# Will this change to a Trainium2 kernel pass its check?

The kernel runs 3 model parts in a row (ditxl, bertb, codegen350) on the 8 cores of one Trainium2 chip. It is written with Tile and Bass and kept as a source tree under src/, which a build step joins into one file. The check builds it, runs it in the instruction-level simulator with the race detector on, and compares the outputs with a reference. The source before the change passes.

## The change

~~~diff
--- a/src/codegen350/ff.py
+++ b/src/codegen350/ff.py
@@ -1,13 +1,13 @@
 from src.common import exchange
 from src.common.kernel import ACT
 from src.codegen350 import config as c
-from src.common.stream import landed
+from src.codegen350.load import COUNTS
 HID, SHARE, SUM = 3, (4, 5), 6
 def up(k, first, last_chunk):
     t, s, pe = k.t, k.s, k.pe
     ps = k.bank(HID)[:, : 4 * c.B].rearrange("p (m b) -> p m b", m=4)
     if first == 0:
-        landed(k, pe, "c_wup")
+        pe.wait_ge(s.late_u, COUNTS["late_u"])
     for m in range(first, last_chunk):
         for j in range(c.KC):
             last = pe.matmul(ps[:, m, :], t.c_wup[:, j, 128 * m : 128 * m + 128], t.c_hT[:, j, :], start=j == 0, stop=j == c.KC - 1)
--- a/src/codegen350/load.py
+++ b/src/codegen350/load.py
@@ -9,16 +9,19 @@
     return tile[:], src.rearrange("b h (p two) e -> (h p) b (two e)", two=2)
 def keys(k, i):
     issue(k, f"c_k{i}", piece(k, "k_past", i, (k.t.c_k0, k.t.c_k1, k.t.c_k2, k.t.c_k3)[i]))
+COUNTS = {"late_q": 48, "late_u": 32, "late_f": 16 * (2 + 2), "late_v": 64}
+def late(k, sem, dmas):
+    for dst, src in dmas:
+        k.sp.dma_start(dst, src).then_inc(sem, 16)
 def qkv(k):
-    issue(k, "c_wqkv", *[(k.t.c_wqkv[:, i], k.ins["codegen350_w_" + n].rearrange("(k p) n -> p k n", p=128)) for i, n in enumerate("qkv")])
-def up(k, depth):
-    issue(k, "c_wup", *parts(k.t.c_wup, k.ins["codegen350_w_up"].rearrange("(k p) n -> p k n", p=128), 1), depth=depth)
-def down(k, depth):
-    issue(k, "c_wdn", *parts(k.t.c_wdn, k.ins["codegen350_w_down"].rearrange("(k p) n -> p k n", p=128), 1), depth=depth)
-def values(k, i, depth):
-    dst, src = piece(k, "v_past", i, (k.t.c_v0, k.t.c_v1, k.t.c_v2, k.t.c_v3)[i])
-    issue(k, f"c_v{i}", *parts(dst, src, 4), depth=depth)
-def out(k, depth):
+    late(k, k.s.late_q, [(k.t.c_wqkv[:, i], k.ins["codegen350_w_" + n].rearrange("(k p) n -> p k n", p=128)) for i, n in enumerate("qkv")])
+def ff(k, i):
+    dst, name = ((k.t.c_wup, "w_up"), (k.t.c_wdn, "w_down"))[i]
+    late(k, (k.s.late_u, k.s.late_f)[i], parts(dst, k.ins["codegen350_" + name].rearrange("(k p) n -> p k n", p=128), dst.shape[1] // 2))
+def values(k, i):
+    late(k, k.s.late_v, [piece(k, "v_past", i, (k.t.c_v0, k.t.c_v1, k.t.c_v2, k.t.c_v3)[i])])
+def out(k):
     src = k.ins["codegen350_w_o"].rearrange("(h e) n -> e h n", h=2)
-    issue(k, "c_wo", *[(k.t.c_wo[64 * i : 64 * i + 64], src) for i in range(2)], depth=depth)
+    for i in range(2):
+        late(k, k.s.late_f, [(k.t.c_wo[64 * i : 64 * i + 64], src)])
 
--- a/src/codegen350/qkv.py
+++ b/src/codegen350/qkv.py
@@ -2,7 +2,7 @@
 from src.common.kernel import ALU
 from src.common.norm_t import Norm, affine, center, mean_pe, scaled, variance
 from src.codegen350 import config as c
-from src.common.stream import landed
+from src.codegen350.load import COUNTS
 BANKS = {"q": 4, "k": 6, "v": 7, "qr": 0, "kr": 6}
 STATS = (0, 4)
 def hand_over(k):
@@ -31,7 +31,7 @@
     for i, n in enumerate("qkv"):
         ps = k.bank(BANKS[n])[:, : c.B]
         if i == 0:
-            landed(k, pe, "c_wqkv")
+            pe.wait_ge(s.late_q, COUNTS["late_q"])
         for j in range(c.KC):
             if i == 0:
                 pe.wait_ge(s.cl_dve, 5 + j)
--- a/src/common/sems.py
+++ b/src/common/sems.py
@@ -1,6 +1,6 @@
 from src.common.stream import NAMES as STREAM
 COMMON = (
-    "su_pool su_fix enda got0 got1 end end2 sent sent_m1 sent_m2 sent_mix sent_h2 sent_h2b sent_hand sent_bmix sent_hc sent_ff sent_x1 sent_pair sent0 own0 sent1 "
+    "su_pool su_fix enda got0 got1 end end2 late_q late_u late_f late_v sent sent_m1 sent_m2 sent_mix sent_h2 sent_h2b sent_hand sent_bmix sent_hc sent_ff sent_x1 sent_pair sent0 own0 sent1 "
     "own1 sent2 own2 at_pe at_max at_row at_exp at_pv at_mix"
 ).split()
 DITXL = (
--- a/src/common/stream.py
+++ b/src/common/stream.py
@@ -2,13 +2,12 @@
 NAMES = [f"stream{i}" for i in range(RING)]
 def parts(dst, src, n):
     return [(dst[:, a : min(a + n, dst.shape[1])], src[:, a : min(a + n, dst.shape[1])]) for a in range(0, dst.shape[1], n)]
-def issue(k, name, *dmas, depth=RING):
+def issue(k, name, *dmas):
     marks = k.landed[name] = {}
     for dst, src in dmas:
         i = k.issued % RING
-        for w in {i, (k.issued - depth) % RING}:
-            if k.counts[w]:
-                k.sp.wait_ge(k.ring[w], k.counts[w])
+        if k.counts[i]:
+            k.sp.wait_ge(k.ring[i], k.counts[i])
         k.counts[i] += 16
         k.issued += 1
         marks[k.ring[i]] = k.counts[i]
--- a/src/plan.py
+++ b/src/plan.py
@@ -43,7 +43,8 @@
 assert received_end <= EARLY_AT + 2 * 6912 and early_end <= MIDDLE_AT and over_wo_end <= ff_at and over_up_end <= ff_at + 10368
 assert c_acts_end <= k2_at and acts_end <= FIRST_AT, (c_acts_end - k2_at, acts_end - FIRST_AT)
 assert FREE >= 0, FREE
-LATE = {"c_wdn", "c_wo", "c_v0", "c_v1", "c_v2", "c_v3"}
+LOADED = {"late_f": {"c_wdn", "c_wo"}, "late_v": {"c_v0", "c_v1", "c_v2", "c_v3"}}
+LATE = LOADED["late_f"] | LOADED["late_v"]
 NEW = {"c_nmax", "c_mrow", "c_ps", "c_dd", "c_u", "c_mix", "c_part"}
 SUM = {"c_pr", "c_blk", "c_y", "c_xo", "c_bdn", "ones", "ident"}
 FIRST = {n for n, *_ in PLAN} - LATE - NEW - SUM | {"ident", "ones", "c_xo", "c_bdn"}
--- a/src/schedule.py
+++ b/src/schedule.py
@@ -9,7 +9,8 @@
 from src.codegen350 import qkv as cqkv
 from src import stream_order as stream
 from src.codegen350 import load as gload
-from src.plan import FIRST, LATE, SECOND, SUM
+from src.codegen350.load import COUNTS
+from src.plan import FIRST, LOADED, SECOND, SUM
 from src.common import exchange, setup
 from src.common.warm import warm
 from src.ditxl import columns, down, heads, ln1, load, mod, oproj, out, own, qkv, stats, up
@@ -94,14 +95,14 @@
     boproj.send_mix(k, 8)
     k.pe.wait_ge(k.s.at_mix, 8)
     k.pe.wait_ge(k.s.up_act, 6)
-    keys.turns(k, 3, (6, 7, 0))
-    up.late(k, 3, 1)
+    keys.turns(k, 3, (6, 7, 1))
+    boproj.project(k)
     keys.turned(k, k.pe, 6)
-    boproj.project(k)
+    up.late(k, 3, 1, 0, 4)
     boproj.ln_start(k)
-    k.pe.wait_ge(k.s.bo_dve, 2)
+    up.late(k, 3, 1, 4)
+    boproj.ln_end(k), ff.exchange_pair(k)
     up.late(k, 4, 0)
-    boproj.ln_end(k), ff.exchange_pair(k)
     k.act.preload_act_table(ACT.Gelu_apprx_tanh)
     up.gelu(k, 1, 1, 2), up.gelu(k, 1, 2, 3), up.gelu(k, 1, 3, 1), up.gelu(k, 1, 4, 0)
     ff.up(k), ff.residual(k)
@@ -119,15 +120,16 @@
     down.down(k, 1, 3, 4)
     k.pe.wait_ge(k.s.br_act, 1)
     out.rows(k, 0)
+    down.down(k, 1, 4, 5)
     k.pool.wait_ge(k.s.sent_hc, exchange.SENT)
     down.send(k, 1, 0)
     keys.turned(k, k.pe, 8)
 def codegen350(k):
     cqkv.ln_start(k)
-    down.down(k, 1, 4, 5)
+    down.down(k, 1, 5, 6), down.send(k, 1, 1)
     cqkv.ln_end(k)
     k.pe.wait_ge(k.s.cl_act, 2)
-    k.pe.wait_ge(k.s.dn_dve, 14)
+    k.pe.wait_ge(k.s.dn_dve, 15)
     keys.turned(k, k.pe, 9)
     for r, bank in ((9, 5), (10, 2), (11, 1)):
         keys.up(k, r, bank)
@@ -145,15 +147,13 @@
     k.pe.wait_ge(k.s.cq_dve, 4)
 def codegen350_end(k):
     scores.maximum(k)
-    down.down(k, 1, 5, 6), down.send(k, 1, 1)
+    down.down(k, 1, 6, 7)
     scores.row(k)
     scores.exps(k)
-    down.down(k, 1, 6, 7)
-    k.pe.wait_ge(k.s.dn_dve, 16)
+    k.pe.wait_ge(k.s.cf_act, 4)
+    down.down(k, 1, 7, 9), down.send(k, 1, 2)
+    k.pe.wait_ge(k.s.dn_dve, 18)
     scores.values(k)
-    k.pe.wait_ge(k.s.cf_act, 4)
-    k.pe.wait_ge(k.s.cs_dve, 6)
-    down.down(k, 1, 7, 9), down.send(k, 1, 2)
     cff.share_down(k, 0), cff.share_down(k, 1)
     cff.share(k), cff.send_share(k)
     for p in range(3):
@@ -170,11 +170,10 @@
                     nc.sync.dma_start(out, src)
     used = lambda names: [v[:] for n, v in vars(t).items() if n in names]
     first = {(s.enda, 1): used(FIRST) + [k.psum[:]], (s.got0, 1): [k.y0[0][:, :], k.y1[:, :]]}
+    for n, tensors in LOADED.items():
+        first[getattr(s, n), COUNTS[n]] = used(tensors)
     with tc.tile_critical(name="layers", done=first):
         stream.stream(k)
-        for n in sorted(LATE):
-            for mark in k.landed[n].items():
-                first.setdefault(mark, []).extend(used({n}))
         start(k)
         ditxl(k)
         bertb(k)
--- a/src/stream_order.py
+++ b/src/stream_order.py
@@ -1,7 +1,6 @@
 from src.bertb import load as b
 from src.codegen350 import load as g
 from src.common.exchange import SENT
-from src.common.stream import landed
 from src.ditxl import load as d
 def stream(k):
     s, wait = k.s, k.sp.wait_ge
@@ -13,9 +12,6 @@
     g.keys(k, 2), g.keys(k, 3)
     wait(s.sent_mix, 3 * SENT)
     b.up(k, 0), b.up(k, 1)
-    g.up(k, 2)
-    wait(s.op1_pe, 4)
-    g.values(k, 1, 2), g.values(k, 2, 2)
     wait(s.sent_hand, 2 * SENT)
     b.down(k)
     g.keys(k, 0)
@@ -23,10 +19,13 @@
     g.keys(k, 1)
     wait(s.bo_pe, 3)
     g.qkv(k)
-    g.values(k, 3, 2)
-    wait(s.up_pe, 10)
-    g.values(k, 0, 2), g.down(k, 2)
+    wait(s.sent_x1, SENT)
+    g.values(k, 2)
+    wait(s.sent_pair, SENT)
+    g.values(k, 1)
     wait(s.sent_hc, SENT)
-    g.out(k, 8)
-    landed(k, k.sp, "c_v0", "c_wdn", "c_wo")
+    g.ff(k, 0)
+    g.values(k, 3), g.values(k, 0)
+    g.ff(k, 1), g.out(k)
+    wait(s.late_v, 64)
 
~~~

## Review

The change replaces ring-counted streaming of the codegen350 weights by four shared semaphores, late_q, late_u, late_f and late_v, and reorders work in src/schedule.py. The part below, lines 80 to 159, holds the lines that the change edits in bertb, codegen350 and codegen350_end, but not its edits in program. Which calls stand before and after the moved down, up and project calls?

~~~text
$ cat -n src/schedule.py | sed -n '80,159p'
80	    down.down(k, 0, 6, 9)
81	    down.total(k, 0, 0), bqkv.hand_over(k, 0)
82	    down.total(k, 0, 1), bqkv.hand_over(k, 1), down.send(k, 0, 2)
83	    rot.masks(k), rot.rows(k)
84	    up.late(k, 0, 1), up.gelu(k, 1, 0, 1)
85	    k.act.preload_act_table_set("natural_log_exp_and_others")
86	    rot.rotation(k, 3)
87	def bertb(k):
88	    bqkv.products(k), bqkv.empty(k)
89	    k.pe.wait_ge(k.s.cr_dve, rot.COLUMNS)
90	    late = lambda m, bank, *span: lambda: up.late(k, m, bank, *span)
91	    bheads.run(k, lambda: (down.total(k, 0, 2), boproj.residual(k)), {
92	        ("q",): late(1, 2, 0, 3), ("v",): late(1, 2, 3, 6), ("T0", 0): late(1, 2, 6), ("T0", 1): late(2, 3, 0, 2), ("T0", 2): late(2, 3, 2, 4), ("row",): late(2, 3, 4, 7), ("T1", 0): late(2, 3, 7),
93	    })
94	    boproj.send_mix(k, 8)
95	    k.pe.wait_ge(k.s.at_mix, 8)
96	    k.pe.wait_ge(k.s.up_act, 6)
97	    keys.turns(k, 3, (6, 7, 0))
98	    up.late(k, 3, 1)
99	    keys.turned(k, k.pe, 6)
100	    boproj.project(k)
101	    boproj.ln_start(k)
102	    k.pe.wait_ge(k.s.bo_dve, 2)
103	    up.late(k, 4, 0)
104	    boproj.ln_end(k), ff.exchange_pair(k)
105	    k.act.preload_act_table(ACT.Gelu_apprx_tanh)
106	    up.gelu(k, 1, 1, 2), up.gelu(k, 1, 2, 3), up.gelu(k, 1, 3, 1), up.gelu(k, 1, 4, 0)
107	    ff.up(k), ff.residual(k)
108	    k.act.preload_act_table_set("natural_log_exp_and_others")
109	    ff.down(k)
110	    down.down(k, 1, 0, 1)
111	    ff.ln_start(k)
112	    down.down(k, 1, 1, 2)
113	    ff.ln_end(k), rot.zeros(k)
114	    cqkv.hand_over(k)
115	    down.down(k, 1, 2, 3)
116	    keys.turns(k, 6, (0, 4, 5))
117	    k.pe.wait_ge(k.s.bd_act, 4)
118	    bout.rows(k, 6)
119	    down.down(k, 1, 3, 4)
120	    k.pe.wait_ge(k.s.br_act, 1)
121	    out.rows(k, 0)
122	    k.pool.wait_ge(k.s.sent_hc, exchange.SENT)
123	    down.send(k, 1, 0)
124	    keys.turned(k, k.pe, 8)
125	def codegen350(k):
126	    cqkv.ln_start(k)
127	    down.down(k, 1, 4, 5)
128	    cqkv.ln_end(k)
129	    k.pe.wait_ge(k.s.cl_act, 2)
130	    k.pe.wait_ge(k.s.dn_dve, 14)
131	    keys.turned(k, k.pe, 9)
132	    for r, bank in ((9, 5), (10, 2), (11, 1)):
133	        keys.up(k, r, bank)
134	    keys.back(k, 10, 2)
135	    k.pe.wait_ge(k.s.ro_act, 2)
136	    cqkv.products(k)
137	    keys.back(k, 9, 5), keys.back(k, 11, 1)
138	    cff.own(k), down.residual(k, 1)
139	    k.act.preload_act_table(ACT.Gelu_apprx_tanh)
140	    cff.up(k, 0, 2)
141	    keys.turned(k, k.pe, 12)
142	    scores.scores(k)
143	    cff.up(k, 2, 4), cff.gelu(k)
144	    k.act.preload_act_table_set("natural_log_exp_and_others")
145	    k.pe.wait_ge(k.s.cq_dve, 4)
146	def codegen350_end(k):
147	    scores.maximum(k)
148	    down.down(k, 1, 5, 6), down.send(k, 1, 1)
149	    scores.row(k)
150	    scores.exps(k)
151	    down.down(k, 1, 6, 7)
152	    k.pe.wait_ge(k.s.dn_dve, 16)
153	    scores.values(k)
154	    k.pe.wait_ge(k.s.cf_act, 4)
155	    k.pe.wait_ge(k.s.cs_dve, 6)
156	    down.down(k, 1, 7, 9), down.send(k, 1, 2)
157	    cff.share_down(k, 0), cff.share_down(k, 1)
158	    cff.share(k), cff.send_share(k)
159	    for p in range(3):
~~~

The schedule shows down.down(1, ...) calls interleaved with keys, cqkv, scores and the dn_dve waits 14 and 16 that the change turns into 15 and 18. The next question is the sync queue: in which order are the streamed loads issued, and behind which semaphore waits?

~~~text
$ cat -n src/stream_order.py | sed -n '1,45p'
1	from src.bertb import load as b
2	from src.codegen350 import load as g
3	from src.common.exchange import SENT
4	from src.common.stream import landed
5	from src.ditxl import load as d
6	def stream(k):
7	    s, wait = k.s, k.sp.wait_ge
8	    d.first(k)
9	    d.second(k)
10	    b.wo(k)
11	    wait(s.sent_m2, SENT)
12	    b.first(k)
13	    g.keys(k, 2), g.keys(k, 3)
14	    wait(s.sent_mix, 3 * SENT)
15	    b.up(k, 0), b.up(k, 1)
16	    g.up(k, 2)
17	    wait(s.op1_pe, 4)
18	    g.values(k, 1, 2), g.values(k, 2, 2)
19	    wait(s.sent_hand, 2 * SENT)
20	    b.down(k)
21	    g.keys(k, 0)
22	    wait(s.sent_bmix, SENT)
23	    g.keys(k, 1)
24	    wait(s.bo_pe, 3)
25	    g.qkv(k)
26	    g.values(k, 3, 2)
27	    wait(s.up_pe, 10)
28	    g.values(k, 0, 2), g.down(k, 2)
29	    wait(s.sent_hc, SENT)
30	    g.out(k, 8)
31	    landed(k, k.sp, "c_v0", "c_wdn", "c_wo")
~~~

Hazard: tiles loaded late overwrite bytes still read, because op1_pe, up_pe and ring waits are replaced by sent_x1, sent_pair and sent_hc. The plan decides which bytes the late tiles take. Where do c_wup, c_wdn, c_wo, c_wqkv and c_v0 to c_v3 lie?

~~~text
$ cat -n src/plan.py | sed -n '1,75p'
1	from concourse import mybir
2	from src.common.arena import BASE, END, run
3	from src.bertb import plan as b
4	from src.codegen350 import plan as c
5	from src.ditxl import plan as d
6	BF, F32 = mybir.dt.bfloat16, mybir.dt.float32
7	f, z = "load", "cout"
8	CONST, at = run(
9	    0,
10	    ("ident", [128, 128], BF, f, z), ("ones", [128, 128], BF, f, z), ("ident_f", [128, 128], F32, f, z), ("eps6", [128, 1], F32, f, z), ("eps5", [128, 1], F32, f, z),
11	)
12	D_COLS, at = d.columns(at)
13	B_COLS, at = b.columns(at)
14	C_CONSTS, EARLY_AT = c.consts(at)
15	EARLY, MIDDLE_AT = d.early(EARLY_AT)
16	D_FF, b_ff_at = d.ff(EARLY_AT)
17	B_FF, c_wup_at = b.ff(b_ff_at)
18	C_WUP, early_end = c.wup(c_wup_at)
19	V3, _ = c.values(EARLY_AT, "bqkv", 3)
20	C_RECEIVED, received_end = c.received(EARLY_AT + 9216)
21	MIDDLE, ROWS_AT = d.middle(MIDDLE_AT)
22	ff_at = MIDDLE_AT + 20736
23	K1, v_at = c.key(MIDDLE_AT, 1, "upc")
24	V12, v_end = c.values(v_at, "upc", 1, 2)
25	B_ROWS, over_wo_end = b.rows(v_end)
26	B_OVER_UP, v0_at = b.over_up(ff_at)
27	V0, over_up_end = c.values(v0_at, "bup", 0)
28	ROWS, FIRST_AT = d.rows(ROWS_AT)
29	B_ACTS, acts_end = b.acts(ROWS_AT)
30	C_WO, _ = c.wo(ROWS_AT)
31	B_FIRST, k2_at = b.first(FIRST_AT)
32	D_MOD2, mod2_end = d.second_mod(k2_at - 18432)
33	assert mod2_end == k2_at
34	C_WQKV, at = c.wqkv(FIRST_AT)
35	C_WDN, at = c.wdn(at)
36	C_ACTS, c_acts_end = c.acts(at)
37	K2, k3_at = c.key(k2_at, 2, "load")
38	K3, k0_at = c.key(k3_at, 3, "load")
39	K0, end = c.key(k0_at, 0, "load")
40	PLAN = CONST + D_COLS + B_COLS + C_CONSTS + EARLY + D_FF + B_FF + C_WDN + C_WUP + V3 + C_RECEIVED + MIDDLE + V12 + B_ROWS + B_OVER_UP + V0
41	PLAN += ROWS + B_ACTS + C_WO + B_FIRST + D_MOD2 + C_WQKV + C_ACTS + K0 + K1 + K2 + K3
42	FREE = END - BASE - end
43	assert received_end <= EARLY_AT + 2 * 6912 and early_end <= MIDDLE_AT and over_wo_end <= ff_at and over_up_end <= ff_at + 10368
44	assert c_acts_end <= k2_at and acts_end <= FIRST_AT, (c_acts_end - k2_at, acts_end - FIRST_AT)
45	assert FREE >= 0, FREE
46	LATE = {"c_wdn", "c_wo", "c_v0", "c_v1", "c_v2", "c_v3"}
47	NEW = {"c_nmax", "c_mrow", "c_ps", "c_dd", "c_u", "c_mix", "c_part"}
48	SUM = {"c_pr", "c_blk", "c_y", "c_xo", "c_bdn", "ones", "ident"}
49	FIRST = {n for n, *_ in PLAN} - LATE - NEW - SUM | {"ident", "ones", "c_xo", "c_bdn"}
50	SECOND = NEW | LATE | {"c_sb", "c_nm", "c_p", "c_z", "c_v", "c_hid", "c_hrow", "c_pr", "ones", "ident"}
51	SECOND |= {"d_wdn", "d_hid", "d_part", "d_pr1", "d_mod", "d_r", "d_y", "d_out"}
~~~

The bank numbers and the dn_dve counts depend on the ditxl down module. Which banks does it use, and which semaphores does it raise and wait for?

~~~text
$ cat -n src/ditxl/down.py | sed -n '1,70p'
1	from src.common import exchange
2	from src.common.kernel import ALU
3	from src.common.stream import landed
4	from src.ditxl import config as c
5	from src.ditxl.qkv import FIXED
6	BANKS = ((0, 4, 5), (2, 3, 1))
7	SUM_BANKS = ((6, 7, 6), (3, 6, 7))
8	def down(k, u, first, last_chunk):
9	    t, s, pe, dve = k.t, k.s, k.pe, k.dve
10	    if first == 0:
11	        if u == 0:
12	            landed(k, pe, "d_wdn")
13	            pe.wait_ge(s.op1_act, 6)
14	            pe.wait_ge(s.bf_dve, 1)
15	            pe.wait_ge(s.su_fix, FIXED)
16	        else:
17	            dve.wait_ge(s.sent_ff, 3 * exchange.SENT)
18	    for m in range(first, last_chunk):
19	        if m >= 3:
20	            pe.wait_ge(s.dn_dve, 9 * u + m - 2)
21	        ps = k.bank(BANKS[u][m % 3])[:, :384]
22	        for j in range(5):
23	            if m == 0:
24	                pe.wait_ge(s.up_act, 5 * u + j + 1)
25	            mm = pe.matmul(ps, t.d_wdn[:, j, 128 * m : 128 * m + 128], t.d_hid[:, j, :], start=j == 0, stop=j == 4)
26	        mm.then_inc(s.dn_pe, 1)
27	        dve.wait_ge(s.dn_pe, 9 * u + m + 1)
28	        dve.tensor_copy(t.d_part[:, :, m, :], ps.rearrange("p (s l) -> p s l", s=8)).then_inc(s.dn_dve, 1)
29	def send(k, u, p):
30	    t, s, f = k.t, k.s, slice(3 * p, 3 * p + 3)
31	    k.pool.wait_ge(s.dn_dve, 9 * u + 3 * p + 3)
32	    exchange.scatter(k, (t.d_pr0, t.d_pr1)[u][:, :, f, :], t.d_part[:, :, f, :], getattr(s, f"x_ff_{u}{p}"), "R p S m l -> S p R m l", s.sent_ff)
33	def residual(k, u):
34	    t, dve = k.t, k.dve
35	    dve.tensor_tensor(t.d_r[:, u], t.d_r[:, u], t.d_mbd[:].unsqueeze(2).to_broadcast([128, c.KC, c.L]), ALU.add).then_inc(k.s.rd_dve, 1)
36	def total(k, u, p):
37	    t, s, pe, dve = k.t, k.s, k.pe, k.dve
38	    ps = k.bank(SUM_BANKS[u][p])[:, : 3 * c.L]
39	    f = slice(3 * p, 3 * p + 3)
40	    pe.wait_ge(getattr(s, f"x_ff_{u}{p}"), exchange.RECV)
41	    if u == 0:
42	        pe.wait_ge(s.up_act, 5)
43	    else:
44	        pe.wait_ge(s.dn_dve, 18)
45	    if p == 2 and u == 0:
46	        pe.wait_ge(s.rd_dve, 4)
47	    for r in range(8):
48	        mm = pe.matmul(ps, t.ident[:], (t.d_pr0, t.d_pr1)[u][:, r, f, :], start=r == 0, stop=r == 7)
49	    mm.then_inc(s.rd_pe, 1)
50	    dve.wait_ge(s.rd_pe, 3 * u + p + 1)
51	    if p == 0:
52	        dve.wait_ge(s.rd_dve, 10 * u + 1)
53	    for m in range(3):
54	        j = 3 * p + m
55	        dve.scalar_tensor_tensor(t.d_y[:, u, j, :], ps[:, c.L * m : c.L * m + c.L], t.d_mod[:, 3, j : j + 1], t.d_r[:, u, j, :], ALU.mult, ALU.add).then_inc(s.rd_dve, 1)
~~~

The change places boproj.project ahead of up.late(3) and removes a bo_dve wait before up.late(4). Which banks and semaphores does the bertb output projection use?

~~~text
$ cat -n src/bertb/oproj.py | sed -n '1,80p'
1	from src.common import exchange
2	from src.common.kernel import ALU, BF
3	from src.common.norm_t import Norm, affine, center, copies, mean_pe, scaled, variance
4	from src.common.stream import landed
5	from src.bertb import config as c
6	TURN, GROUP, STATS = 0, (4, 5), (6, 7)
7	def residual(k):
8	    t, s, dve = k.t, k.s, k.dve
9	    dve.wait_ge(s.rd_dve, 7)
10	    dve.wait_ge(s.bc_dve, 1)
11	    dve.tensor_tensor(t.b_xb[:], t.d_y[:, 0, : c.KC, :], t.b_cols[:, c.B_O : c.B_O + 6].unsqueeze(2).to_broadcast([128, c.KC, c.L]), ALU.add).then_inc(s.bo_dve, 1)
12	def send_mix(k, at_mix):
13	    k.pool.wait_ge(k.s.at_mix, at_mix)
14	    exchange.scatter(k, k.t.b_mr[:], k.t.b_mix[:], k.s.x_bmix, "R (S b) i f -> S (i b) R f", k.s.sent_bmix)
15	def project(k):
16	    t, s, pe, dve = k.t, k.s, k.pe, k.dve
17	    ps = k.bank(TURN, dt=BF)[:, : c.KC * c.L].rearrange("p (f l) -> p f l", l=c.L)
18	    pe.wait_ge(s.x_bmix, exchange.RECV)
19	    for f in range(c.KC):
20	        last = pe.transpose(ps[:, f, :], t.b_mr[:, f, :], t.ident[: c.L, : c.L])
21	    last.then_inc(s.bo_pe, 1)
22	    dve.wait_ge(s.bo_pe, 1)
23	    dve.tensor_tensor(t.b_mT[:], ps, t.b_cols[:, c.B_V : c.B_V + 6].unsqueeze(2).to_broadcast([128, c.KC, c.L]), ALU.add).then_inc(s.bo_dve, 1)
24	    landed(k, pe, "b_wo")
25	    pe.wait_ge(s.bo_dve, 2)
26	    for g in range(2):
27	        out = k.bank(GROUP[g])[:, : 3 * c.L]
28	        for m in range(3):
29	            f = 3 * g + m
30	            for j in range(c.KC):
31	                last = pe.matmul(out[:, c.L * m : c.L * m + c.L], t.b_wo[:, j, 128 * f : 128 * f + 128], t.b_mT[:, j, :], start=j == 0, stop=j == c.KC - 1)
32	        last.then_inc(s.bo_pe, 1)
33	        dve.wait_ge(s.bo_pe, 2 + g)
34	        f = slice(3 * g, 3 * g + 3)
35	        dve.tensor_tensor(t.b_r[:, f, :], out.rearrange("p (f l) -> p f l", l=c.L), t.b_xb[:, f, :], ALU.add).then_inc(s.bo_dve, 1)
36	def ln(k):
37	    t, s = k.t, k.s
38	    return Norm(t.b_r[:], t.b_rb[:], t.b_c[:], t.b_sq[:], t.b_rstd[:], t.b_t[:], t.eps5[:], c.D, STATS, (s.bo_pe, s.bo_dve, s.bo_act), {"pe": 3, "dve": 2, "act": 0})
39	def ln_start(k):
40	    m = ln(k)
41	    copies(k, m, 2), mean_pe(k, m, 2), center(k, m, 2)
42	def ln_end(k):
43	    m, t = ln(k), k.t
44	    variance(k, m, 2), scaled(k, m, 2), affine(k, m, 2, t.b_x1[:], t.b_cols[:, c.G_A : c.G_A + 6], t.b_cols[:, c.B_A : c.B_A + 6])
~~~

down.down(1, m) cycles banks 2, 3, 1 (down.py line 6), so m=5 and m=8 use bank 1, m=6 uses bank 2 and m=7 uses bank 3. Hazards: these banks against scores, keys and cff, and the dropped cs_dve wait. Which banks and semaphores does scores use?

~~~text
$ cat -n src/codegen350/scores.py | sed -n '1,80p'
1	from src.common.kernel import ACT, ALU, AX, BF
2	from src.codegen350 import config as c
3	from src.codegen350.keys import key_t
4	S, TURN, SELF, ROW, SP, DEN, OUT = 0, 4, 5, 6, 7, 1, 2
5	def four(k, bank):
6	    return k.bank(bank)[:, : 4 * c.B].rearrange("p (i b) -> p i b", i=4)
7	def scores(k):
8	    t, s, pe, dve = k.t, k.s, k.pe, k.dve
9	    ps = four(k, S)
10	    pe.wait_ge(s.cq_dve, 3)
11	    for b in range(c.B):
12	        last = pe.matmul(ps[:, :, b], key_t(k, b), t.c_qbd[:, :, b], start=b == 0, stop=False, skip_group_check=True)
13	    last.then_inc(s.cs_pe, 1)
14	    dve.wait_ge(s.cs_pe, 1)
15	    for h in range(2):
16	        at = slice(64 * h, 64 * h + 64)
17	        dve.tensor_copy(t.c_sb[at], ps[at, 2 * h : 2 * h + 2, :]).then_inc(s.cs_dve, 1)
18	def maximum(k):
19	    t, s, pe, dve = k.t, k.s, k.pe, k.dve
20	    tp = k.bank(TURN, dt=BF)[: c.B, :256].rearrange("b (r n) -> b r n", r=2)
21	    own = k.bank(SELF)[: c.B, :2]
22	    pe.wait_ge(s.cs_dve, 2)
23	    pe.wait_ge(s.cq_dve, 4)
24	    pe.wait_ge(s.cq_act, 2)
25	    for r in range(2):
26	        pe.transpose(tp[:, r, :], t.c_sb[:, r, :], t.ident[:])
27	    for h in range(2):
28	        last = pe.matmul(own[:, h : h + 1], t.c_z[:, h, :], t.ones[:64, 0:1], start=True, stop=True)
29	    last.then_inc(s.cs_pe, 1)
30	    dve.wait_ge(s.cs_pe, 2)
31	    dve.reduce_max(t.c_nm[:], tp.rearrange("b r (h n) -> b h r n", h=2), axis=AX.XY, negate=True).then_inc(s.cs_dve, 1)
32	    dve.wait_ge(s.cs_dve, 3)
33	    dve.scalar_tensor_tensor(t.c_nmax[:], own, -1.0, t.c_nm[:], ALU.mult, ALU.min).then_inc(s.cs_dve, 1)
34	def row(k):
35	    t, s, pe, dve = k.t, k.s, k.pe, k.dve
36	    row = k.bank(ROW)[0:1, : 2 * c.B].rearrange("p (h b) -> p h b", h=2)
37	    pe.wait_ge(s.cs_dve, 4)
38	    for h in range(2):
39	        last = pe.matmul(row[:, h, :], t.c_nmax[:, h : h + 1], t.ident[: c.B, : c.B], start=True, stop=True)
40	    last.then_inc(s.cs_pe, 1)
41	    dve.wait_ge(s.cs_pe, 3)
42	    dve.tensor_copy(t.c_mrow[:], row).then_inc(s.cs_dve, 1)
43	def exps(k):
44	    t, s, pe, act = k.t, k.s, k.pe, k.act
45	    ps, sp = four(k, S), k.bank(SP)[:, : 2 * c.B]
46	    flat = lambda v: v.rearrange("p h b -> p (h b)")
47	    pe.wait_ge(s.cs_dve, 5)
48	    for h in range(2):
49	        pe.matmul(ps, t.c_hrow[:, h, :], t.c_mrow[:, h : h + 1, :].to_broadcast([1, 4, c.B]), start=False, stop=h == 1, skip_group_check=True)
50	    pe.matmul(sp, t.ones[:64, :], flat(t.c_z[:]), start=True, stop=False)
51	    pe.matmul(sp, t.ones[0:1, :], flat(t.c_mrow[:]), start=False, stop=True).then_inc(s.cs_pe, 1)
52	    act.wait_ge(s.cs_pe, 4)
53	    for h in range(2):
54	        at = slice(64 * h, 64 * h + 64)
55	        act.activation(t.c_p[at, 2 * h : 2 * h + 2, :], ps[at, 2 * h : 2 * h + 2, :], ACT.Exp, scale=c.SCALE).then_inc(s.cs_act, 1)
56	    act.activation(flat(t.c_ps[:]), sp, ACT.Exp, scale=c.SCALE).then_inc(s.cs_act, 1)
57	def values(k):
58	    t, s, pe, act, dve = k.t, k.s, k.pe, k.act, k.dve
59	    den = k.bank(DEN)[:, : 2 * c.B].rearrange("p (h b) -> p h b", h=2)
60	    out = four(k, OUT)
61	    by_head = lambda v: v.rearrange("p (h r) b -> p h r b", h=2)
62	    pe.wait_ge(s.cs_act, 2)
63	    for r in range(2):
64	        last = pe.matmul(den, t.ones[:], by_head(t.c_p[:])[:, :, r, :], start=r == 0, stop=r == 1)
65	    last.then_inc(s.cs_pe, 1)
66	    for b in range(c.B):
67	        v = (t.c_v0, t.c_v1, t.c_v2, t.c_v3)[b // c.PIECE][:, b % c.PIECE, :]
68	        last = pe.matmul(out[:, :, b], v, t.c_p[:, :, b], start=True, stop=True)
69	    last.then_inc(s.cs_pe, 1)
70	    dve.wait_ge(s.cs_act, 3)
71	    dve.wait_ge(s.cs_pe, 5)
72	    dve.tensor_add(t.c_dd[:], den, t.c_ps[:]).then_inc(s.cs_dve, 1)
73	    act.wait_ge(s.cs_dve, 6)
74	    act.activation(t.c_dd[:], t.c_dd[:], ACT.Ln).then_inc(s.cs_act, 1)
75	    act.wait_ge(s.cs_act, 4)
76	    act.activation(t.c_dd[:], t.c_dd[:], ACT.Exp, scale=-1.0).then_inc(s.cs_act, 1)
77	    dve.wait_ge(s.cq_act, 2)
78	    dve.tensor_mul(t.c_u[:], t.c_ps[:64], t.c_v[:]).then_inc(s.cs_dve, 1)
79	    o = by_head(out)
80	    dve.wait_ge(s.cs_pe, 6)
~~~

The offsets in src/plan.py also depend on the ditxl regions. Which ditxl tiles lie in the early, ff, middle and rows regions?

~~~text
$ cat -n src/ditxl/plan.py | sed -n '1,75p'
1	from concourse import mybir
2	from src.common.arena import run
3	from src.ditxl.config import D, E, KC, L, M1, M2, NT, ROWS, T
4	BF, F32 = mybir.dt.bfloat16, mybir.dt.float32
5	def columns(at):
6	    col = [128, KC]
7	    return run(
8	        at,
9	        ("d_rows", [ROWS, 128], BF, "load", "ln1"), ("d_cols", [128, ROWS], F32, "ln1", "cattn"), ("d_bm", [128, M2], F32, "ln1", "attn"),
10	        ("d_rows1", [M1, 128], BF, "load", "ln1"), ("d_b1", [128, M1], F32, "ln1", "ln1"), ("d_cond", [2, 128], BF, "load", "ln1"), ("d_cc", [128, 2], F32, "ln1", "ln1"),
11	        ("d_th", [128, 2], F32, "ln1", "ln1"), ("d_half", [128, 2], F32, "ln1", "ln1"), ("d_silu", [128, 2], BF, "ln1", "attn"),
12	        ("d_m1", [128, M1], F32, "ln1", "ln1"), ("d_m1r", [KC, 2, 128], F32, "ln1", "ln1"), ("d_sel9", [KC, 8, KC], F32, "load", "load"), ("d_sel", [8 * KC, KC], F32, "load", "attn"),
13	        ("d_sh1", col, BF, "ln1", "qkv"), ("d_sc1", col, F32, "ln1", "qkv"),
14	        ("d_m2", [128, M2], F32, "qkv", "attn"), ("d_m2r", [KC, 4, 128], F32, "qkv", "attn"), ("d_bqk", [128, 4], F32, "qkv", "qkv"), ("d_bv", [1, 144], BF, "qkv", "qkv"),
15	        ("d_mod", [128, 4, KC], F32, "attn", "cattn"), ("d_mbo", col, F32, "attn", "oproj"), ("d_mbd", col, F32, "attn", "cattn"),
16	        ("d_st", [128, NT, 3, 6], F32, "ln1", "ln1"), ("d_mv", [128, NT, 2], F32, "ln1", "ln1"), ("d_rs", [128, NT], F32, "ln1", "ln1"),
17	        ("d_nmax", [128, 2 * NT], BF, "attn", "attn"), ("d_rec", [128, NT, 1], F32, "attn", "attn"),
18	    )
19	def early(at):
20	    x, at = run(at, ("d_x", [128, NT, D], BF, "load", "ln1"), ("d_xh", [128, 3, D], BF, "ln1", "ln1"))
21	    p, _ = run(x[0][3], ("d_pT", [128, 2, NT, T], BF, "attn", "attn"))
22	    qk, _ = run(x[0][3], ("d_qk", [128, NT, 288], BF, "qkv", "qkv"))
23	    xt, at = run(at, ("d_xT", [128, KC, T], BF, "ln1", "qkv"), ("d_wm1", [128, 128 * M1], BF, "load", "ln1"), ("d_wm1b", [16, 128 * M1], BF, "load", "ln1"))
24	    rest, at = run(
25	        at,
26	        ("d_ws", [128, 3, KC, 144], BF, "ln1", "qkv"), ("d_wqkv", [128, 3, KC, 144], BF, "load", "qkv"),
27	        *((f"d_{n}T{h}", [128, T], BF, "load", "attn") for n in "qk" for h in range(2)), ("d_vA", [128, NT, 2, E + 1], BF, "load", "attn"),
28	    )
29	    return x + p + qk + xt + rest, at
30	def second_mod(at):
31	    return run(at, ("d_wm2", [128, 128 * M2], BF, "load", "attn"), ("d_wm2b", [16, 128 * M2], BF, "load", "attn"))
32	def middle(at):
33	    return run(at, ("d_wo", [128, KC, D], BF, "load", "oproj"), ("d_wup", [128, KC, 576], BF, "load", "boproj"), ("d_wdn", [128, 5, D], BF, "load", "cqkv"))
34	def rows(at):
35	    ch, f = [128, 2, KC, L], "oproj"
36	    first, mid = run(
37	        at,
38	        ("d_mix", [128, NT, 144], BF, "attn", "attn"), ("d_mr", [L, 2, 8, 144], BF, "load", f), ("d_xo", [2 * L, D], BF, "load", f),
39	        ("d_xb", ch, F32, "attn", f), ("d_mT", ch, BF, f, f), ("d_rb", ch, BF, f, f), ("d_c", ch, BF, f, f),
40	        ("d_sq", ch, BF, f, f), ("d_rstd", [128, 2, L], F32, f, f), ("d_t", ch, BF, f, f),
41	    )
42	    blocks, _ = run(mid, ("d_m1a", [8 * KC, 2, 128], F32, "load", "ln1"), ("d_m2a", [8 * KC, 4, 128], F32, "load", "attn"))
43	    last, end = run(
44	        mid,
45	        ("d_h2", ch, BF, f, "upn"), ("d_out", [L, 2, D], BF, "upn", "cattn"), ("d_r", ch, F32, f, "cattn"), ("d_y", ch, BF, "dnc", "cattn"),
46	    )
47	    return first + blocks + last, end
48	def ff(at):
49	    every = [128, 8, KC, L]
50	    return run(
51	        at,
52	        ("d_h2a0", every, BF, "oproj", "upn"), ("d_pr0", every, BF, "oproj", "upn"), ("d_h2a1", every, BF, "oproj", "boproj"),
53	        ("d_hid", [128, 5, 384], BF, "upc", "cqkv"), ("d_part", every, BF, "dnc", "cattn"), ("d_pr1", every, BF, "oproj", "cattn"),
54	    )
~~~

The readers of the late tiles need their landing waits. Which waits do cff.up, share_down and the output projection carry before reading c_wup, c_wdn and c_wo?

~~~text
$ cat -n src/codegen350/ff.py | sed -n '1,75p'
1	from src.common import exchange
2	from src.common.kernel import ACT
3	from src.codegen350 import config as c
4	from src.common.stream import landed
5	HID, SHARE, SUM = 3, (4, 5), 6
6	def up(k, first, last_chunk):
7	    t, s, pe = k.t, k.s, k.pe
8	    ps = k.bank(HID)[:, : 4 * c.B].rearrange("p (m b) -> p m b", m=4)
9	    if first == 0:
10	        landed(k, pe, "c_wup")
11	    for m in range(first, last_chunk):
12	        for j in range(c.KC):
13	            last = pe.matmul(ps[:, m, :], t.c_wup[:, j, 128 * m : 128 * m + 128], t.c_hT[:, j, :], start=j == 0, stop=j == c.KC - 1)
14	    if last_chunk == 4:
15	        last.then_inc(s.cf_pe, 1)
16	def gelu(k):
17	    t, s = k.t, k.s
18	    ps = k.bank(HID)[:, : 4 * c.B].rearrange("p (m b) -> p m b", m=4)
19	    k.act.wait_ge(s.cf_pe, 1)
20	    for m in range(4):
21	        k.act.activation(t.c_hid[:, m, :], ps[:, m, :], ACT.Gelu_apprx_tanh, bias=t.b_cols[:, 62 + m : 63 + m]).then_inc(s.cf_act, 1)
22	def own(k):
23	    t = k.t
24	    for arm in k.dve.switch_core_id(n=128):
25	        k.dve.tensor_copy(t.c_xo[:], t.c_x[:, arm.logical % 8 % c.XC, :]).then_inc(k.s.cl_dve, 1)
26	def share_down(k, a):
27	    o, at = k.bank(SHARE[a])[: c.B, :], slice(512 * a, 512 * a + 512)
28	    k.pe.wait_ge(k.s.cf_act, 4)
29	    for m in range(4):
30	        k.pe.matmul(o, k.t.c_hid[:, m, :], k.t.c_wdn[:, m, at], start=m == 0, stop=False, skip_group_check=True)
31	def share(k):
32	    t, s, pe, act, dve = k.t, k.s, k.pe, k.act, k.dve
33	    pe.wait_ge(s.cs_dve, 10)
34	    for a in range(2):
35	        o, at = k.bank(SHARE[a])[: c.B, :], slice(512 * a, 512 * a + 512)
36	        for h in range(2):
37	            last = pe.matmul(o, t.c_mix[:, h, :], t.c_wo[:, h, at], start=False, stop=h == 1, skip_group_check=True)
38	        last.then_inc(s.cf_pe, 1)
39	    act.wait_ge(s.cf_pe, 2)
40	    act.copy(t.c_part[:, :512], k.bank(SHARE[0])[: c.B, :]).then_inc(s.cf_act, 1)
41	    dve.wait_ge(s.cf_pe, 3)
42	    dve.tensor_copy(t.c_part[:, 512:], k.bank(SHARE[1])[: c.B, :]).then_inc(s.cf_dve, 1)
43	def send_share(k):
44	    t, s, pool = k.t, k.s, k.pool
45	    pool.wait_ge(s.cf_act, 5)
46	    pool.wait_ge(s.cf_dve, 1)
47	    exchange.scatter(k, t.c_pr[:], t.c_part[:], s.x_part, "R t (S f) -> S t R f")
48	def finish(k):
49	    t, s, pe, dve, pool = k.t, k.s, k.pe, k.dve, k.pool
50	    ps = k.bank(SUM)[: c.B, :128]
51	    pe.wait_ge(s.cl_dve, 13)
52	    pe.matmul(ps, t.c_xo[:], t.ident[:], start=True, stop=False)
53	    pe.matmul(ps, t.ones[0:1, : c.B], t.c_bdn[:], start=False, stop=False)
54	    pe.wait_ge(s.x_part, exchange.RECV)
55	    for r in range(8):
56	        last = pe.matmul(ps, t.ident[: c.B, : c.B], t.c_pr[:, r, :], start=False, stop=r == 7)
57	    last.then_inc(s.cf_pe, 1)
58	    dve.wait_ge(s.cf_pe, 4)
59	    dve.tensor_copy(t.c_blk[:], ps).then_inc(s.cf_dve, 1)
60	    pool.wait_ge(s.cf_dve, 2)
61	    exchange.gather(k, t.c_y[:], t.c_blk[:], s.x_out, "R t f -> S t R f")
~~~

Offsets put c_v1 and c_v2 in d_wo bytes and c_v0 in d_wup bytes, all now loaded later than before. The open point is how share_down and the output projection wait for late_f. Where is done of tile_critical described?

~~~text
$ grep -rnE 'tile_critical|done\b' docs
(library or docs, not printed)
~~~

The cqkv module waits for late_q and owns hand_over, the source of sent_hc. What does hand_over wait for, and which banks do ln_start, ln_end and products use?

~~~text
$ cat -n src/codegen350/qkv.py | sed -n '1,80p'
1	from src.common import exchange
2	from src.common.kernel import ALU
3	from src.common.norm_t import Norm, affine, center, mean_pe, scaled, variance
4	from src.codegen350 import config as c
5	from src.common.stream import landed
6	BANKS = {"q": 4, "k": 6, "v": 7, "qr": 0, "kr": 6}
7	STATS = (0, 4)
8	def hand_over(k):
9	    k.dve.wait_ge(k.s.bd_dve, 11)
10	    k.dve.tensor_copy(k.t.c_yo[:], k.t.b_y[:, :, 48 - c.OWN :]).then_inc(k.s.bs_dve, 1)
11	    k.pool.wait_ge(k.s.bs_dve, 4)
12	    exchange.gather(k, k.t.c_ya[:], k.t.c_yo[:], k.s.x_hand_c, "R p k l -> S p R k l", k.s.sent_hc)
13	def ln(k):
14	    t, s = k.t, k.s
15	    base = {"pe": 0, "dve": 1, "act": -1}
16	    return Norm(t.c_x[:], t.c_x[:], t.c_c[:], t.c_sq[:], t.c_rstd[:], t.c_t[:], t.eps5[:], c.D, STATS, (s.cl_pe, s.cl_dve, s.cl_act), base, c.SUMS)
17	def ln_start(k):
18	    t, s, m = k.t, k.s, ln(k)
19	    k.dve.wait_ge(s.x_hand_c, exchange.RECV)
20	    for i in range(2):
21	        out = t.c_x[:, :, 48 * i : 48 * i + 48].rearrange("p j (s l) -> p s j l", l=c.OWN)
22	        k.dve.tensor_copy(out, t.c_ya[:, 4 * i : 4 * i + 4, :, :]).then_inc(s.cl_dve, 1)
23	    k.pe.wait_ge(s.cl_dve, 2)
24	    mean_pe(k, m, 1), center(k, m, 1)
25	def ln_end(k):
26	    t, m = k.t, ln(k)
27	    variance(k, m, 1), scaled(k, m, 1)
28	    affine(k, m, 1, t.c_hT[:], t.b_cols[:, 46:54], t.b_cols[:, 54:62], [j % c.XC for j in range(c.KC)])
29	def products(k):
30	    t, s, pe, dve, act = k.t, k.s, k.pe, k.dve, k.act
31	    for i, n in enumerate("qkv"):
32	        ps = k.bank(BANKS[n])[:, : c.B]
33	        if i == 0:
34	            landed(k, pe, "c_wqkv")
35	        for j in range(c.KC):
36	            if i == 0:
37	                pe.wait_ge(s.cl_dve, 5 + j)
38	            last = pe.matmul(ps, t.c_wqkv[:, i, j, :], t.c_hT[:, j, :], start=j == 0, stop=j == c.KC - 1)
39	        last.then_inc(s.cq_pe, 1)
40	    act.wait_ge(s.cq_pe, 3)
41	    for h in range(2):
42	        act.copy(t.c_v[:, h, :], k.bank(BANKS["v"])[64 * h : 64 * h + 64, : c.B]).then_inc(s.cq_act, 1)
43	    qr = k.bank(BANKS["qr"])[:, : 4 * c.B].rearrange("p (i b) -> p i b", i=4)
44	    kr = k.bank(BANKS["kr"])[:, : 2 * c.B].rearrange("p (h b) -> p h b", h=2)
45	    dve.wait_ge(s.cq_pe, 1)
46	    dve.tensor_copy(t.c_q[:], k.bank(BANKS["q"])[:, : c.B]).then_inc(s.cq_dve, 1)
47	    pe.wait_ge(s.cq_dve, 1)
48	    for i in range(4):
49	        last = pe.matmul(qr[:, i, :], t.c_rot4[:, i, :], t.c_q[:], start=True, stop=True)
50	    last.then_inc(s.cq_pe, 1)
51	    dve.wait_ge(s.cq_pe, 2)
52	    dve.tensor_copy(t.c_k[:], k.bank(BANKS["k"])[:, : c.B]).then_inc(s.cq_dve, 1)
53	    dve.wait_ge(s.cq_pe, 4)
54	    dve.tensor_copy(t.c_qbd[:], qr).then_inc(s.cq_dve, 1)
55	    pe.wait_ge(s.cq_dve, 2)
56	    for h in range(2):
57	        last = pe.matmul(kr[:, h, :], t.c_rot4[:, 2 * h, :], t.c_k[:], start=True, stop=True)
58	    last.then_inc(s.cq_pe, 1)
59	    dve.wait_ge(s.cq_pe, 5)
60	    dve.wait_ge(s.cq_dve, 3)
61	    own = t.c_qbd[:64].rearrange("p (h r) b -> p h r b", h=2)[:, :, 0, :]
62	    dve.tensor_mul(t.c_z[:], own, kr[:64]).then_inc(s.cq_dve, 1)
~~~

Chain found: PE runs late(4, 0), then ff.up and ff.down, then hand_over waits bd_dve 11 and its send raises sent_hc. The search pointed to docs/trainium-docs/programming-models/02-tile.md lines 118 to 160. What does done require?

~~~text
$ cat -n docs/trainium-docs/programming-models/02-tile.md | sed -n '116,172p'
(library or docs, not printed)
~~~

By that page, if done= lists a tile under a semaphore value, Tile holds later code that needs the section's work on that tile until the value is reached; the change lists c_wdn and c_wo under late_f. Hazard: the tile counts in COUNTS must equal the increments of the loads. COUNTS sets late_u to 32 for parts of c_wup with step shape[1] // 2, which needs an even KC. Which values do KC and PIECE take in the config modules?

~~~text
$ grep -rnE '^(.*\b(KC|PIECE|XC|GROUP|HC|SUMS|RING)\b.*=|D, .*=|RING)' src
src/ditxl/config.py:1:D, T, E, FF = 1152, 768, 72, 4608
src/ditxl/config.py:2:KC = 9
src/ditxl/mod.py:50:        last = pe.matmul(ps[: c.KC, 128 * a : 128 * a + 128], mine[:, c.KC * a : c.KC * a + c.KC], t.ident_f[:], start=True, stop=True)
src/ditxl/mod.py:61:        last = pe.matmul(k.bank(bank)[:, c.KC * a : c.KC * a + c.KC], every[:, a, :], t.d_sel[:], start=True, stop=True)
src/ditxl/own.py:8:    ps = k.bank(bank, dt=BF)[:, : c.KC * 2 * c.L].rearrange("p (f h l) -> p f h l", h=2, l=c.L)
src/ditxl/own.py:14:    ps = k.bank(bank, dt=BF)[:, : c.KC * 2 * c.L].rearrange("p (f h l) -> p f h l", h=2, l=c.L)
src/ditxl/qkv.py:69:            last = pe.matmul(ps[:, 144 * i : 144 * i + 144], t.d_xT[:, j, n : n + 128], t.d_ws[:, 2, j, :], start=False, stop=j == c.KC - 1, skip_group_check=True)
src/ditxl/ln1.py:20:    slot = k.bank(3 * (j % 2), 3)[:, : 128 * c.KC].rearrange("p (f n) -> p f n", n=128)
src/ditxl/oproj.py:7:GROUP = ((1, 2, 3), (5, 0, 4))
src/ditxl/oproj.py:21:    ps = k.bank(TURN[u], dt=BF)[:, : c.KC * c.L].rearrange("p (f l) -> p f l", l=c.L)
src/common/stream.py:1:RING = 8
src/bertb/ff.py:23:            pe.matmul(at(q, i), t.b_up[:], t.ident[: c.HC, m : m + 1].to_broadcast([c.HC, c.L]), start=i == 0, stop=False, skip_group_check=True)
src/bertb/ff.py:34:                last = pe.matmul(at(q, i), t.b_wup[:, j, 128 * m : 128 * m + 128], x[:, j, :], start=False, stop=j == c.KC - 1, skip_group_check=True)
src/bertb/ff.py:47:            last = k.pe.matmul(out, t.b_wdn[:, m, at : at + 128], t.b_hid[:, c.HC * tokens + m, :], start=m == 0 and f == 0, stop=m == c.HC - 1, skip_group_check=True)
src/bertb/config.py:1:D, T, E, FF = 768, 384, 64, 3072
src/bertb/config.py:2:KC, NT, L = 6, 3, 48
src/bertb/config.py:6:HC = 12
src/bertb/oproj.py:6:TURN, GROUP, STATS = 0, (4, 5), (6, 7)
src/bertb/oproj.py:17:    ps = k.bank(TURN, dt=BF)[:, : c.KC * c.L].rearrange("p (f l) -> p f l", l=c.L)
src/codegen350/config.py:1:D, B, E = 1024, 96, 64
src/codegen350/config.py:3:KC, XC = 8, 6
src/codegen350/config.py:4:SUMS = [0, 1, 2, 3, 4, 5, 0, 1]
src/codegen350/config.py:7:PIECE = 24
src/codegen350/config.py:8:GROUP = 8
src/codegen350/keys.py:27:    out, src = v[:, i : i + c.GROUP, :], ps.rearrange("p (b n) -> p b n", n=128)
~~~

KC is 8 and PIECE 24 of B 96, so late_u gets 2 and late_v 4 increments of 16, matching COUNTS. Does the changed kernel pass the check?

## Verdict

1. Late weights leave the ring for late_q, late_u, late_f and late_v; PE chunks move.
2. Counts: KC 8 and c_wdn's 4 give two parts each, so 48, 32, 64 and 64 are full sums. Each wait asks for the full sum. late_f has no body wait, but done lists it, and Tile adds that wait.
3. Bytes: c_v1, c_v2 lie in d_wo; op1_pe guarded them, now bo_pe 3 ahead on SP, raised by PE after oproj. c_v0 lies in d_wup; up_pe 10 becomes sent_hc, behind late(4), ff.up, ff.down and hand_over. c_wup, c_v3 and c_wdn keep sent_mix or bo_pe ahead. c_k1 and b_wdn rest on sent_bmix and sent_hand; the bqkv send was not read, so likely closed.
4. Bank 0: project waits bo_dve 2 itself.
5. down: dn_dve 15 covers bank 1 before keys.up(11). Chunk 6 takes bank 2 before OUT; chunk 7 waits cf_act 4 for bank 3; chunk 8 precedes DEN, and dn_dve 18 precedes values, replacing cs_dve 6. send(1, 1) waits dn_dve 15, other slices.
6. Greatest risk, the lost overwrite guards, comes out ordered.

Forecast: passes.

## The check

~~~text
tile_stack_ditxl_bertb_codegen350.py: 43 modules, 1945 lines
Relative error of output 0 in the simulator: 2.536e-03
Relative error of output 1 in the simulator: 5.820e-03
Relative error of output 2 in the simulator: 7.356e-03
1 passed
~~~

## What the pass rests on

The check passed with relative errors of 2.536e-03, 5.820e-03 and 7.356e-03, which answers that the changed kernel passes. This patch takes away the PE wait for dn_dve 18 before scores.values. Does the race detector then find the DEN matmul on bank 1 against the copy of down chunk 8?

The wait for dn_dve 18 holds PE until DVE has copied chunks 6, 7 and 8 out of banks 2, 3 and 1. scores.values then writes DEN to bank 1 and OUT to bank 2. Without it, values waits for cs_act 2, raised by ACT after the exps matmuls that precede chunks 7 and 8, so nothing orders the first DEN matmul after the DVE read of chunk 8 in bank 1. PE likely overwrites the bank during or before that copy, which is a data race.

~~~diff
--- a/src/schedule.py
+++ b/src/schedule.py
@@ -152,7 +152,6 @@
     scores.exps(k)
     k.pe.wait_ge(k.s.cf_act, 4)
     down.down(k, 1, 7, 9), down.send(k, 1, 2)
-    k.pe.wait_ge(k.s.dn_dve, 18)
     scores.values(k)
     cff.share_down(k, 0), cff.share_down(k, 1)
     cff.share(k), cff.send_share(k)
~~~

Data race: the race detector likely stops the run with a RaceCondition on PSUM bank 1, between a PE matmul of scores.values writing DEN and the DVE tensor_copy of down chunk 8 reading it.

~~~text
tile_stack_ditxl_bertb_codegen350.py: 43 modules, 1944 lines
E   concourse.bass_interp.WorkerRaceCondition: Worker process crashed during simulation: 1 (exit code 1), 2 (exit code 1), 3 (exit code 1), 4 (exit code 1), 5 (exit code 1), 6 (exit code 1), 7 (exit code 1), 8 (exit code 1)
E   Worker 1 raised bass_rust.PsumBankConflict: PSUM bank conflict (core 0): DVE READ(banks) and the earlier PE WRITE(banks) both use PSUM bank 1, partitions 0-31, and nothing orders them: the earlier instruction is PE instruction #1658 and engine DVE is only synchronized with PE instructions through #1656. Two engines may not access one 2048-byte PSUM bank within the same 32-partition quadrant at the same time, reads included and whether or not their bytes overlap (here partitions 0-127 on PE and 0-127 on DVE): the bank is one single-ported RAM per partition and the hardware does not arbitrate. On trn2 the NEFF runs to completion and NRT reports TRAINIUM_NC_ERROR_TYPE_PSUM_COLLISION (NRT_EXEC_COMPLETED_WITH_ERR, code 1004), a colliding read can return corrupted data and a colliding Activation or DVE write is mostly dropped; measured for every pairing of a PE write, an Activation read or write and a DVE read or write in one block, clean across quadrants and across banks. Order the two with a semaphore wait, or put them on different banks. (neuron-cc's scheduler fences such pairs, in 
E   Prior Instruction I-6502 :  PE Matmult out=[dt.float32@banks_set+512:[[4096, 128], [1, 192]]] in=[dt.bfloat16@timed_kernel/c_p_236_set+96:[[384, 128], [192, 2], [1, 96]], dt.bfloat16@timed_kernel/ones_95_set:[[128, 128], [1, 128]]] start_tensor_calc=False stop_tensor_calc=True tile_size=(128, 128) tile_position=(0, 0)  update:S[cs_pe]++1 layer=timed_kernel
E   Current Instruction I-6497 : DVE TensorCopy wait:S[dn_pe]>=18 out=[dt.bfloat16@timed_kernel/d_part_157_set+384:[[3456, 128], [432, 8], [1, 48]]] in=[dt.float32@banks_set+512:[[4096, 128], [1, 384]]]  update:S[dn_dve]++1 layer=timed_kernel
E   Prior WRITE AP: PhysicalAccessPattern(ap=[[4096, 128], [1, 192]], offset=512, dtype=dt.float32, dynamic_ap_info=None, memref='banks', memsetref='banks_set', shape_register=None, bass_ap=None)
E   Current READ AP: PhysicalAccessPattern(ap=[[4096, 128], [1, 384]], offset=512, dtype=dt.float32, dynamic_ap_info=None, memref='banks', memsetref='banks_set', shape_register=None, bass_ap=None)
E   Prior Instruction Traceback:
E     File "test_sim_stack_ditxl_bertb_codegen350.py", line 1161, in test_tile_stack_ditxl_bertb_codegen350
E       _rtest()
E     File "test_sim_stack_ditxl_bertb_codegen350.py", line 867, in test_tile_stack_ditxl_bertb_codegen350
E       _ret = tile_stack_ditxl_bertb_codegen350_kernel(tc, ins, outs)
E     File "src/main.py:29, in tile_stack_ditxl_bertb_codegen350_kernel
E       schedule__program(k)
E     File "src/schedule.py:190, in schedule__program
E       schedule__codegen350_end(k)
E     File "src/schedule.py:155, in schedule__codegen350_end
E       codegen350_scores__values(k)
E     File "src/codegen350/scores.py:64, in codegen350_scores__values
E       last = pe.matmul(den, t.ones[:], by_head(t.c_p[:])[:, :, r, :], start=r == 0, stop=r == 1)
E   Current Instruction Traceback:
E     File "test_sim_stack_ditxl_bertb_codegen350.py", line 1161, in test_tile_stack_ditxl_bertb_codegen350
E       _rtest()
E     File "test_sim_stack_ditxl_bertb_codegen350.py", line 867, in test_tile_stack_ditxl_bertb_codegen350
E       _ret = tile_stack_ditxl_bertb_codegen350_kernel(tc, ins, outs)
E     File "src/main.py:29, in tile_stack_ditxl_bertb_codegen350_kernel
E       schedule__program(k)
E     File "src/schedule.py:190, in schedule__program
E       schedule__codegen350_end(k)
E     File "src/schedule.py:154, in schedule__codegen350_end
E       ditxl_down__down(k, 1, 7, 9), ditxl_down__send(k, 1, 2)
E     File "src/ditxl/down.py:28, in ditxl_down__down
E       dve.tensor_copy(t.d_part[:, :, m, :], ps.rearrange("p (s l) -> p s l", s=8)).then_inc(s.dn_dve, 1)
E   (The other workers' errors are in this exception's `raised`, and on stderr.)
1 failed
~~~

## Why

In src/schedule.py the change moves down chunks 7 and 8 ahead of scores.values and raises the PE wait on dn_dve from 16 to 18. Chunks 6, 7 and 8 use PSUM banks 2, 3 and 1, and scores.values writes DEN to bank 1 and OUT to bank 2. dn_dve reaches 18 when DVE has copied chunk 8 into d_part. With that wait the check passed; with only that line removed, the run stopped with PsumBankConflict on bank 1, between a DEN matmul on PE and that copy on DVE. The runs do not isolate the load semaphores, the overwrite guards or the other moved calls.

In both passing versions PE waited on dn_dve until earlier down chunks had been copied out of banks 1 and 2 before scores.values wrote there; dropping it from the changed version failed on bank 1.

Read before the verdict: src/schedule.py:80-159, src/stream_order.py:1-45, src/plan.py:1-75, src/ditxl/down.py:1-70, src/bertb/oproj.py:1-80, src/codegen350/scores.py:1-80, src/ditxl/plan.py:1-75, src/codegen350/ff.py:1-75, src/codegen350/qkv.py:1-80, docs/trainium-docs/programming-models/02-tile.md:116-172.
